# Will this change to a Trainium2 kernel pass its check?

The kernel runs 3 model parts in a row (cnx2, whispe, mpt1b) on the 8 cores of one Trainium2 chip. It is written with Tile and Bass and kept as a source tree under src/, which a build step joins into one file. The check builds it, runs it in the instruction-level simulator with the race detector on, and compares the outputs with a reference. The source before the change passes.

## The change

~~~diff
--- a/src/common/root.py
+++ b/src/common/root.py
@@ -24,8 +24,9 @@
                 cc.remote_dma(places[rank, h], src[starts[h]:starts[h] + 16 * tiles, :], remote_sem=sem, pid=to.peer_pid, routing_id=to.peer_routing_id, dma_engine_mask=few(to.peer_dma_mask, engines))
             if rank == 0:
                 cc.wait_inc(sem, 16 * engines, acquire=[buf[:, :]])
-    def store(self, name, out):
+    def store(self, name, out, after):
         first, tiles, _ = PARTS[name]
+        self.g.nc.sync.keepalive_nop([self.g.nc.sync.lower_ap(after[:])])
         for arm in self.g.tc.SwitchCoreId([mybir.EngineType.SP], n=128):
             if arm.logical % 8 == 0:
                 self.g.nc.sync.dma_start(out=out[first:first + 128 * tiles, :], in_=self.bufs[name][:, :])
--- a/src/schedule.py
+++ b/src/schedule.py
@@ -49,19 +49,18 @@
         fold(g, s)
         columns(g, s, t["rows2"], config2.N_COLS, b[0], t["cols2"])
     st.issue("load.residual", load1.residual(g), queue=g.nc.scalar)
-    st.issue("load.K0", g.K[:4] + load2.qkv_weights(g))
+    st.issue("load.K0", g.K[:4] + load2.qkv_weights(g), after=[t["h12"]])
     consts.selections(g.nc, t, L)
     qkv3.slope_bias(g)
     with L.section("cnx2.up") as s:
         mix3.clear_weights(g, s)
         grn.sizes(g, s, b[7], up(g, s))
     grn.send(g)
-    st.issue("load.wq", g.w3[:1] + g.K[4:7] + g.wo2)
+    st.issue("load.wq", g.w3[:1] + g.K[4:7])
     with L.section("cnx2.gap2") as s:
-        flip(g, s, 0)
-        flip(g, s, 1)
+        for c in range(3):
+            flip(g, s, c)
         columns(g, s, t["rows3"], 16, b[1], t["cols3"])
-        warm(g, s, 4, b[7], t["wdn1"])
     for c in range(3):
         with L.section(f"cnx2.down{c}") as s:
             ready = None
@@ -70,6 +69,7 @@
                 act_table(g, ACT.Exp)
             down1.down(g, s, c, ready)
         down1.send(g, c)
+    st.issue("load.K7", [g.K[7], (t["wo2a"], g.wo2[0][1][:2])], sent=[t["yp12"]])
     with L.section("cnx2.owned") as s:
         down1.down(g, s, 3, only=0)
         m = merge(g, s, False, b[6])
@@ -86,11 +86,10 @@
         g.ex.gather(t["yA"][:, h, :], t["y0"][64 * h:64 * h + 16, :], "R i c -> S (R i) c")
     with L.section("whispe.gap") as s:
         down1.down(g, s, 3, only=1, ring="down1 rest")
-        for c in range(2, 7):
+        for c in range(3, 8):
             flip(g, s, c)
         fold3(g, s, "q")
-    down1.send(g, 3)
-    st.issue("load.o2", g.mlp2, sent=[t["hs2b"]])
+    st.issue("load.o2", [(t["wo2a"], g.wo2[0][1][2:]), g.wo2[1]], sent=[t["hs2b"]])
     a = g.attention = Attention(g)
     with L.section("whispe.first") as s:
         m_q, m_k, m_v = qkv(g, s)
@@ -106,7 +105,7 @@
         a.keep(s, 0)
     a.send_first()
     g.root.collect("y0", t["y0"], 4)
-    st.issue("load.w3", g.w3[1:2] + g.K[7:] + g.V[:7] + g.w3[2:], after=[t["rmixA"]])
+    st.issue("load.w3", g.mlp2 + g.w3[1:2], after=[t["rmixA"]])
 def first_rows(g):
     t, b, st, L, a = g.t, g.banks, g.stream, g.lanes, g.attention
     with L.section("whispe.attend") as s:
@@ -172,17 +171,15 @@
     with L.section("whispe.normB") as s:
         m = oproj(g, s, False, b[4])
         m, _ = pair_norm(g, s, "_B", b[4][:], t["zB"], b[4], config2.EPS, [m], keep=t["x2B"])
-        merge(g, s, True, b[7])
         to_mlp = t["zB"], pair_blocks, (b[5], b[6]), [((t["hsBa"], t["hsBb"]), t["cols2"], config2.COL_GM, config2.COL_BM)], ([m], [m])
         to_channels(g, s, *to_mlp, chunks=(0,))
     with L.section("whispe.normB2") as s:
         to_channels(g, s, *to_mlp, chunks=(1,))
     for c in "ab":
         g.ex.gather(t["hm" + c][:], t["hsB" + c][:], "R p k c -> S p R k c")
-    with L.section("mpt1b.gap") as s:
-        act_table(g, ACT.Exp)
-        flip(g, s, 7, ring="late", dve_too=False)
-    st.issue("load.V", g.V[7:] + load3.out_weights(g), after=[t["hmb"]])
+    down1.send(g, 3)
+    act_table(g, ACT.Exp)
+    st.issue("load.V", g.w3[2:] + g.V + load3.out_weights(g), sent=[t["hsBb"]])
 def next_token(g):
     t, b, L = g.t, g.banks, g.lanes
     with L.section("mpt1b.queries") as s:
@@ -190,7 +187,6 @@
         m, _ = pair_norm(g, s, "_3", t["y1A"][:], t["z3"], t["y1A"], config3.EPS, [m])
         m = qkv3.channels(g, s, b[1:3], [m])
         qkv3.queries(g, s, b[0], m)
-    g.root.collect("y0B", t["y0B"], 4)
     with L.section("mpt1b.scores") as s:
         m_w = fold3(g, s, "v")
         m = scores(g, s, b[1], b[2])
@@ -204,11 +200,11 @@
         with L.section(f"whispe.down{c}") as s:
             mlp.down(g, s, c)
         mlp.send(g, c)
-    for n in ("y0", "y0B"):
-        g.root.store(n, g.outs[0])
     with L.section("mpt1b.mix") as s:
+        merge(g, s, True, b[7])
         mix3.mix(g, s, b[0], b[2], b[6], m)
     mix3.send(g)
+    g.root.collect("y0B", t["y0B"], 4)
 def end(g):
     t, b, L = g.t, g.banks, g.lanes
     with L.section("mpt1b.residual") as s:
@@ -220,6 +216,8 @@
     with L.section("mpt1b.project") as s:
         out3.project(g, s, b[0])
     out3.send(g)
+    for n in ("y0", "y0B"):
+        g.root.store(n, g.outs[0], t["y11"])
     for c in range(2):
         g.root.store_gathered(f"y1{c}", g.outs[1])
     with L.section("mpt1b.finish") as s:
~~~

## Review

The diff moves weight loads, flips, sends and the merge of bank 7. How does src/schedule.py, up to line 80, order these stages before the change?

~~~text
$ cat -n src/schedule.py | sed -n '1,80p'
1	from src.cnx2 import down as down1, grn, load as load1, norm as norm1
2	from src.cnx2.conv import conv
3	from src.cnx2.fold import fold
4	from src.cnx2.merge import merge
5	from src.cnx2.up import up
6	from src.common import consts
7	from src.common.consts import ACT
8	from src.common.norm import pair_norm
9	from src.common.order import Ring
10	from src.common.transpose import columns, pair_blocks, to_channels
11	from src.common.warm import act_table, warm
12	from src.mpt1b import config as config3, load as load3, mix as mix3, out as out3, qkv as qkv3
13	from src.mpt1b.cache import flip
14	from src.mpt1b.fold import fold as fold3
15	from src.mpt1b.scores import scores
16	from src.whispe import config as config2, load as load2, mlp, mlp_first
17	from src.whispe.attend import Attention
18	from src.whispe.oproj import oproj
19	from src.whispe.qkv import qkv
20	def run(g):
21	    b = g.banks
22	    g.rings = {"flip": Ring(*b[3:7]), "late": Ring(b[3], b[7]), "down1": Ring(*b[0:6]), "down1 rest": Ring(b[1], b[2]), "down2": Ring(*(b[i] for i in (2, 4, 5, 7, 0, 3, 6)))}
23	    begin(g)
24	    layer_1(g)
25	    enter_whispe(g)
26	    first_rows(g)
27	    own_rows(g)
28	    next_token(g)
29	    end(g)
30	def begin(g):
31	    nc, t, st = g.nc, g.t, g.stream
32	    st.issue("load.window", load1.window(g))
33	    st.issue("load.vectors1", load1.vectors(g), queue=nc.scalar)
34	    consts.identities(nc, t, g.lanes)
35	    with g.lanes.section("begin.warm") as s:
36	        warm(g, s, 3, g.banks[5], t["brows"], by="ones")
37	    st.issue("load.up1", load1.up_weights(g))
38	    g.K, g.V = load3.cache(g, "K"), load3.cache(g, "V")
39	    g.wo2, g.mlp2, g.w3 = load2.out_weights(g), load2.mlp(g), load3.weights(g)
40	    st.issue("load.down1", load1.down_weights(g) + load2.vectors(g) + load2.bias_rows(g) + load3.vectors(g))
41	def layer_1(g):
42	    t, b, st, L = g.t, g.banks, g.stream, g.lanes
43	    with L.section("cnx2.rows") as s:
44	        act_table(g, ACT.Gelu_apprx_tanh)
45	        norm1.channels(g, s, norm1.norm(g, s, conv(g, s)))
46	    norm1.send(g)
47	    with L.section("cnx2.gap") as s:
48	        warm(g, s, 14, b[7], t["wup1a"])
49	        fold(g, s)
50	        columns(g, s, t["rows2"], config2.N_COLS, b[0], t["cols2"])
51	    st.issue("load.residual", load1.residual(g), queue=g.nc.scalar)
52	    st.issue("load.K0", g.K[:4] + load2.qkv_weights(g))
53	    consts.selections(g.nc, t, L)
54	    qkv3.slope_bias(g)
55	    with L.section("cnx2.up") as s:
56	        mix3.clear_weights(g, s)
57	        grn.sizes(g, s, b[7], up(g, s))
58	    grn.send(g)
59	    st.issue("load.wq", g.w3[:1] + g.K[4:7] + g.wo2)
60	    with L.section("cnx2.gap2") as s:
61	        flip(g, s, 0)
62	        flip(g, s, 1)
63	        columns(g, s, t["rows3"], 16, b[1], t["cols3"])
64	        warm(g, s, 4, b[7], t["wdn1"])
65	    for c in range(3):
66	        with L.section(f"cnx2.down{c}") as s:
67	            ready = None
68	            if c == 0:
69	                ready = grn.scale(g, s)
70	                act_table(g, ACT.Exp)
71	            down1.down(g, s, c, ready)
72	        down1.send(g, c)
73	    with L.section("cnx2.owned") as s:
74	        down1.down(g, s, 3, only=0)
75	        m = merge(g, s, False, b[6])
76	        m, _ = pair_norm(g, s, "_2", b[6][:], t["z2"], b[6], config2.EPS, [m], keep=t["y0"])
77	        to_whispe = t["z2"], pair_blocks, (b[7], b[0]), [((t["hs2a"], t["hs2b"]), t["cols2"], config2.COL_GA, config2.COL_BA)], ([m], [m])
78	        to_channels(g, s, *to_whispe, chunks=(0,))
79	    with L.section("cnx2.owned2") as s:
80	        to_channels(g, s, *to_whispe, chunks=(1,))
~~~

Lines 41 to 80 show load.K0 at line 52, two flips at 61 and 62 and the down1 stages. The tail of src/schedule.py matters because the merge of bank 7 and the root stores move there. Which lines from 161 on follow the moved merge, collect and store statements?

~~~text
$ cat -n src/schedule.py | sed -n '161,235p'
161	        a.value(s, 7)
162	        a.keep(s, 6)
163	        a.keep(s, 7)
164	    a.send()
165	def own_rows(g):
166	    t, b, st, L = g.t, g.banks, g.stream, g.lanes
167	    with L.section("whispe.owned") as s:
168	        warm(g, s, 6, b[4], t["wdn2"])
169	        fold3(g, s, "k")
170	        mlp_first.owned(g, s, b[0])
171	    mlp_first.send_owned(g)
172	    with L.section("whispe.normB") as s:
173	        m = oproj(g, s, False, b[4])
174	        m, _ = pair_norm(g, s, "_B", b[4][:], t["zB"], b[4], config2.EPS, [m], keep=t["x2B"])
175	        merge(g, s, True, b[7])
176	        to_mlp = t["zB"], pair_blocks, (b[5], b[6]), [((t["hsBa"], t["hsBb"]), t["cols2"], config2.COL_GM, config2.COL_BM)], ([m], [m])
177	        to_channels(g, s, *to_mlp, chunks=(0,))
178	    with L.section("whispe.normB2") as s:
179	        to_channels(g, s, *to_mlp, chunks=(1,))
180	    for c in "ab":
181	        g.ex.gather(t["hm" + c][:], t["hsB" + c][:], "R p k c -> S p R k c")
182	    with L.section("mpt1b.gap") as s:
183	        act_table(g, ACT.Exp)
184	        flip(g, s, 7, ring="late", dve_too=False)
185	    st.issue("load.V", g.V[7:] + load3.out_weights(g), after=[t["hmb"]])
186	def next_token(g):
187	    t, b, L = g.t, g.banks, g.lanes
188	    with L.section("mpt1b.queries") as s:
189	        m = mlp_first.total(g, s)
190	        m, _ = pair_norm(g, s, "_3", t["y1A"][:], t["z3"], t["y1A"], config3.EPS, [m])
191	        m = qkv3.channels(g, s, b[1:3], [m])
192	        qkv3.queries(g, s, b[0], m)
193	    g.root.collect("y0B", t["y0B"], 4)
194	    with L.section("mpt1b.scores") as s:
195	        m_w = fold3(g, s, "v")
196	        m = scores(g, s, b[1], b[2])
197	        m = *m, qkv3.values(g, s, b[3], m_w)
198	        act_table(g, ACT.Gelu_apprx_tanh)
199	        for n, bank in enumerate((b[4], b[5], b[7], b[1])):
200	            if n == 3:
201	                L.pe.wait(*m)
202	            mlp.up(g, s, n, bank)
203	    for c in range(3):
204	        with L.section(f"whispe.down{c}") as s:
205	            mlp.down(g, s, c)
206	        mlp.send(g, c)
207	    for n in ("y0", "y0B"):
208	        g.root.store(n, g.outs[0])
209	    with L.section("mpt1b.mix") as s:
210	        mix3.mix(g, s, b[0], b[2], b[6], m)
211	    mix3.send(g)
212	def end(g):
213	    t, b, L = g.t, g.banks, g.lanes
214	    with L.section("mpt1b.residual") as s:
215	        out3.residual(g, s, (b[1], b[3]))
216	    for c in range(2):
217	        with L.section(f"whispe.total{c}") as s:
218	            mlp.total(g, s, c, b[6])
219	        g.root.gather(f"y1{c}", t[f"y1{c}"])
220	    with L.section("mpt1b.project") as s:
221	        out3.project(g, s, b[0])
222	    out3.send(g)
223	    for c in range(2):
224	        g.root.store_gathered(f"y1{c}", g.outs[1])
225	    with L.section("mpt1b.finish") as s:
226	        out3.finish(g, s)
227	    out3.store(g)
~~~

Lines 161 to 227 show that merge at line 175, collect at 193 and stores at 207 and 208 all move. Which file in src holds the placement code?

~~~text
$ grep -rnE 'def issue|class Stream|class Root|class Ring|keepalive_nop|def flip|def merge|def out_weights|def send|place\(|offset' src
src/mpt1b/mix.py:38:def send(g):
src/mpt1b/cache.py:3:def flip(g, s, c, ring="flip", dve_too=True):
src/mpt1b/load.py:14:def out_weights(g):
src/mpt1b/out.py:18:def send(g):
src/cnx2/down.py:13:def send(g, c):
src/cnx2/norm.py:26:def send(g):
src/cnx2/grn.py:21:def send(g):
src/cnx2/merge.py:3:def merge(g, s, rest, bank):
src/common/arena.py:26:    def place(self, name, region, at, shape, dtype):
src/common/arena.py:32:        return self.nc.alloc_sbuf_tensor_at(name, shape, dtype, offset=self.base + start + at)
src/common/arena.py:34:        return {n: self.place(n, *where) for n, where in plan.items()}
src/common/stream.py:3:class Stream:
src/common/stream.py:12:    def issue(self, name, loads, after=(), sent=(), queue=None):
src/common/stream.py:18:                    queue.keepalive_nop([queue.lower_ap(t[:]) for t in after])
src/common/order.py:16:class Ring:
src/common/root.py:11:class Root:
src/whispe/mlp.py:21:def send(g, c):
src/whispe/mlp_first.py:29:def send(g):
src/whispe/mlp_first.py:43:def send_owned(g):
src/whispe/attend.py:78:    def send_first(self):
src/whispe/attend.py:81:    def send(self):
src/whispe/load.py:16:def out_weights(g):
src/build.py:20:    return SRC.parent / (module.replace(".", "/") + ".py")
src/build.py:47:        self.prefix = "" if name == "src.main" else name.removeprefix("src.").replace(".", "_") + "__"
src/build.py:89:            self.edits.append((n.lineno, n.col_offset, n.end_col_offset, new))
src/build.py:95:                self.edit(n.lineno, n.col_offset, n.id, new)
src/build.py:103:                        self.edits.append((a.lineno, a.col_offset, a.end_col_offset, f"{a.name} as {self.prefix}{short}"))
src/build.py:105:                        self.edits.append((a.lineno, a.col_offset, a.end_col_offset, f"{a.name}, {short} as {self.prefix}{short}"))
src/build.py:108:            self.edits.append((n.lineno, n.col_offset, n.end_col_offset, "global " + ", ".join(self.prefix + x for x in n.names)))
src/build.py:112:            self.edit(n.lineno, line.index(n.name.encode(), line.index(b"class " if isinstance(n, ast.ClassDef) else b"def ", n.col_offset) + 4), n.name, self.prefix + n.name)
src/build.py:181:    def place(name):
src/build.py:186:                place(x)
src/build.py:191:            place(name)
src/build.py:195:        where.append((len(out), name.replace(".", "/") + ".py"))
~~~

The matches place memory planning in src/common/arena.py. The memory plan decides whether the earlier or later loads meet bytes of other tiles. Where does src/common/arena.py place regions, and which names does it hold?

~~~text
$ cat -n src/common/arena.py | sed -n '1,60p'
1	from concourse import mybir
2	SIZE = 212480
3	REGIONS, _at = {}, 0
4	for _name, _bytes in (
5	    ("const", 8192),
6	    ("wa", 16384),
7	    ("wb", 38912),
8	    ("ks", 32768),
9	    ("kt", 32768),
10	    ("d", 14336),
11	    ("h1", 12288),
12	    ("hd", 8192),
13	    ("yr", 12288),
14	    ("s1", 12544),
15	    ("s2", 23808),
16	):
17	    REGIONS[_name] = (_at, _bytes)
18	    _at += _bytes
19	assert _at <= SIZE, _at
20	class Arena:
21	    def __init__(self, nc, stack):
22	        self.nc = nc
23	        stack.enter_context(nc.sbuf_tensor("arena", [128, SIZE], mybir.dt.uint8))
24	        self.base = nc.sbuf_base - SIZE
25	        self.banks = [stack.enter_context(nc.psum_tensor(f"bank{i}", [128, 512], mybir.dt.float32)) for i in range(8)]
26	    def place(self, name, region, at, shape, dtype):
27	        size = mybir.dt.size(dtype)
28	        for n in shape[1:]:
29	            size *= n
30	        start, room = REGIONS[region]
31	        assert at % 32 == 0 and at + size <= room, (name, at, size, room)
32	        return self.nc.alloc_sbuf_tensor_at(name, shape, dtype, offset=self.base + start + at)
33	    def place_all(self, plan):
34	        return {n: self.place(n, *where) for n, where in plan.items()}
~~~

The arena has regions const, wa, wb, ks, kt, d, h1, hd, yr, s1 and s2 whose tiles are placed by offset, so by design tiles share bytes. Which tiles share each region, and at what offsets, in the plans of src?

~~~text
$ grep -rnE '\("(wa|wb|ks|kt|d|h1|hd|yr|s1|s2|const)", ' src
src/mpt1b/plan.py:4:    **{f"K{c}": ("ks", 4096 * c, [128, PER, 2, 128], BF) for c in range(CHUNKS)},
src/mpt1b/plan.py:5:    **{f"V{c}": ("ks", 4096 * c, [128, PER, 2, 128], BF) for c in range(CHUNKS)},
src/mpt1b/plan.py:6:    **{f"KT{c}": ("kt", 4096 * c, [128, PER, 2, 2, 64], BF) for c in range(CHUNKS)},
src/mpt1b/plan.py:7:    "wq3": ("wa", 0, [128, 16, 256], BF), "wk3": ("wa", 8192, [128, 16, 256], BF), "wv3": ("d", 0, [128, 16, 256], BF),
src/mpt1b/plan.py:8:    "wo3": ("yr", 0, [128, 16, 2, 128], BF),
src/mpt1b/plan.py:9:    "rmix3": ("h1", 8192, [128, 8, 128], BF), "ry2": ("hd", 0, [128, 8, 128], BF),
src/mpt1b/plan.py:10:    "z3": ("s1", 0, [128, 512], BF),
src/mpt1b/plan.py:11:    "h3a": ("s1", 1024, [128, 4, 64], BF), "h3b": ("s1", 1536, [128, 4, 64], BF),
src/mpt1b/plan.py:12:    "qT3": ("s1", 3072, [128, 128], BF), "prod3": ("s1", 3328, [128, 128], F32), "vT3": ("s1", 3840, [128, 128], F32),
src/mpt1b/plan.py:13:    "S3": ("s1", 4352, [128, 128], F32), "T3": ("s1", 4864, [128, 129], F32), "P3": ("s1", 5408, [128, 128], BF),
src/mpt1b/plan.py:14:    "D3": ("s1", 5920, [128, 128], BF), "mix3": ("s1", 6176, [128, 128], BF), "pT3": ("s1", 11584, [128, 2, 64, 2], BF),
src/mpt1b/plan.py:15:    "o3": ("s1", 6432, [128, 128], BF), "y1r": ("s1", 6944, [128, 1024], BF), "y2": ("s1", 8992, [128, 1024], BF),
src/mpt1b/plan.py:16:    "rows3": ("const", 7424, [16, 128], BF), "mxT": ("s1", 11520, [128, 1], F32), "smT": ("s1", 11552, [128, 1], F32),
src/cnx2/plan.py:4:    "wup1a": ("wa", 0, [128, 4, 512], BF), "wup1b": ("wa", 4096, [128, 4, 512], BF), "wdn1": ("wa", 8192, [128, 4, 1024], BF),
src/cnx2/plan.py:5:    "xw": ("hd", 0, [124, 1024], BF), "hid1": ("hd", 2048, [128, 4, 768], BF),
src/cnx2/plan.py:6:    "diag": ("d", 0, [128, 56, 128], BF),
src/cnx2/plan.py:7:    **{f"{n}1{c}": (region, 2048 * tiles[0], [128, len(tiles), 1024], BF) for n, region in (("yp", "d"), ("yr", "yr")) for c, tiles in enumerate(CHUNKS)},
src/cnx2/plan.py:8:    **{f"h1{c}": ("h1", 4096 * c, [128, 8, 8, ROWS], BF) for c in range(OWN // ROWS)},
src/cnx2/plan.py:9:    "xT0": ("s1", 0, [128, 4, 102], BF), "xT1": ("s1", 832, [128, 4, 102], BF), "z1": ("s1", 1664, [96, 1024], BF),
src/cnx2/plan.py:10:    "hs1": ("s1", 3712, [128, OWN // ROWS, 8, ROWS], BF),
src/cnx2/plan.py:11:    "xr1": ("s1", 5248, [96, 1024], BF), "ls1": ("s1", 7296, [128, 1024], BF),
src/cnx2/plan.py:12:    "rows1": ("s1", 9344, [72, 128], BF), "move": ("s1", 9600, [128, 102], BF), "move32": ("s1", 11040, [128, 102], F32),
src/cnx2/plan.py:13:    "junk1": ("s1", 9856, [128, 256], BF),
src/cnx2/plan.py:14:    "st1": ("s1", 10624, [96, 2, 6], F32), "mv1": ("s1", 10688, [96, 2], F32), "rs1": ("s1", 10720, [96, 1], F32),
src/cnx2/plan.py:15:    "nm1": ("s1", 10752, [96, 1], F32), "sq1": ("s1", 12096, [128, 12], F32), "size1": ("s1", 10816, [128, 4], F32),
src/cnx2/plan.py:16:    "part1": ("s1", 10848, [128, 1], F32), "allp1": ("s1", 10880, [128, 1], F32), "mine1": ("s1", 9856 + 512, [1, 1], F32), "tot1": ("s1", 10912, [128, 4], F32),
src/cnx2/plan.py:17:    "inv1": ("s1", 10944, [128, 1], F32), "sc1": ("s1", 10976, [128, 4], F32), "gs1": ("s1", 11008, [128, 4], F32),
src/cnx2/plan.py:18:    "y0": ("s2", 0, [128, 512], BF), "y0B": ("s2", 1024, [64, 512], BF),
src/common/arena.py:5:    ("const", 8192),
src/common/arena.py:6:    ("wa", 16384),
src/common/arena.py:7:    ("wb", 38912),
src/common/arena.py:8:    ("ks", 32768),
src/common/arena.py:9:    ("kt", 32768),
src/common/arena.py:10:    ("d", 14336),
src/common/arena.py:11:    ("h1", 12288),
src/common/arena.py:12:    ("hd", 8192),
src/common/arena.py:13:    ("yr", 12288),
src/common/arena.py:14:    ("s1", 12544),
src/common/arena.py:15:    ("s2", 23808),
src/common/root.py:5:PLAN = {"land_y10": ("kt", 0, [128, 2, 1024], BF), "land_y11": ("kt", 4096, [128, 2, 1024], BF)}
(66 lines in all)
~~~

The first 40 matches show wv3 on region d at 0 with the yp1 tiles, wo3 on yr at 0 with the yr1 tiles, V over K in ks, and land_y10 on kt. Where do the src/whispe tiles of the moved loads and the merge lie?

~~~text
$ grep -rnE '"(wa|wb|ks|kt|d|h1|hd|yr|s1|s2|const)", |CHUNKS =|OWN_ROWS|^ROWS|^OWN' src/whispe
src/whispe/config.py:4:CHUNKS = ((0, 1), (2,), (3,))
src/whispe/plan.py:5:    "wqkv2": ("wb", 0, [128, 3, 8, 128], BF), "wo2a": ("wb", 6144, [128, 4, 1024], BF), "wo2b": ("wb", 14336, [128, 4, 1024], BF),
src/whispe/plan.py:6:    "wup2": ("wb", 22528, [128, 8, 512], BF), "wdn2": ("wb", 30720, [128, 4, 1024], BF),
src/whispe/plan.py:7:    **{f"{n}2{c}": ("wb", at + 2048 * tiles[0], [128, len(tiles), 1024], BF) for n, at in (("yp", 6144), ("yr", 14336)) for c, tiles in enumerate(CHUNKS)},
src/whispe/plan.py:8:    "h2a": ("h1", 0, [128, 8, 4, 64], BF), "h2b": ("h1", 4096, [128, 8, 4, 64], BF),
src/whispe/plan.py:9:    "hma": ("h1", 0, [128, 8, 4, 64], BF), "hmb": ("h1", 4096, [128, 8, 4, 64], BF),
src/whispe/plan.py:10:    "yA": ("h1", 8192, [128, 2, 512], BF), "rmixA": ("h1", 10240, [128, 8, 64], BF), "rmix": ("h1", 11264, [128, 8, 64], BF),
src/whispe/plan.py:11:    "rypAa": ("hd", 4096, [128, 256], BF), "rypAb": ("hd", 4608, [128, 256], BF), "rsA": ("hd", 5120, [128, 512], BF),
src/whispe/plan.py:12:    "hid2": ("d", 8192, [128, 4, 512], BF),
src/whispe/plan.py:13:    "rows2": ("s1", 12288, [48, 128], BF),
src/whispe/plan.py:14:    "z2": ("s2", 2048, [128, 512], BF), "zA": ("s2", 3072, [128, 512], BF), "zB": ("s2", 2048, [128, 512], BF),
src/whispe/plan.py:15:    "hs2a": ("s2", 4096, [128, 4, 64], BF), "hs2b": ("s2", 4608, [128, 4, 64], BF),
src/whispe/plan.py:16:    "qT": ("s2", 5120, [128, 512], BF), "kT": ("s2", 6144, [128, 512], BF), "v2": ("s2", 7168, [128, 4, 128], BF),
src/whispe/plan.py:17:    **{f"Pw{i}": ("s2", at, [128, 512], BF) for i, at in enumerate((8192, 9216, 19072, 20096))},
src/whispe/plan.py:18:    "PT0": ("s2", 10240, [128, 4, 128], BF), "PT1": ("s2", 11264, [128, 4, 128], BF),
src/whispe/plan.py:19:    "mixA": ("s2", 12288, [128, 64], BF), "mixT": ("s2", 12416, [128, 8, 4, 16], BF), "x2A": ("s2", 13440, [128, 512], F32),
src/whispe/plan.py:20:    "hAa": ("s2", 15488, [128, 4, 64], BF), "hAb": ("s2", 16000, [128, 4, 64], BF), "hidA": ("s2", 16512, [128, 4, 64], BF),
src/whispe/plan.py:21:    "ypAa": ("s2", 17024, [128, 256], BF), "ypAb": ("s2", 17536, [128, 256], BF), "sA": ("s2", 3072, [16, 512], BF), "y1A": ("s2", 18048, [128, 512], BF),
src/whispe/plan.py:22:    "x2B": ("s2", 19072, [128, 512], F32), "hsBa": ("s2", 21120, [128, 4, 64], BF), "hsBb": ("s2", 21632, [128, 4, 64], BF),
src/whispe/plan.py:23:    "y10": ("s2", 22144, [128, 512], BF), "y11": ("s2", 2048, [128, 512], BF),
src/whispe/plan.py:24:    **{n: (*where, F32) for n, where in stats_plan(("_2", "_A", "_3", "_B"), "s2", 23168).items()},
src/whispe/plan.py:25:    **{f"{n}{2 * r + i}": (region, at + 64 * j + 32 * i, [128, 1], F32) for r, (region, at) in enumerate((("s2", 23680), ("s1", 12160))) for j, n in enumerate(("mx", "sm")) for i in range(2)},
~~~

The whispe plan puts yp2 and yr2 over wo2a and wo2b in wb, and hid2 on d at 8192. Hazards opened: hid2, wv3 or wo3 landing on yp13 or yr13 before down1.send or merge. What are the cnx2 CHUNKS, and who touches yp1 and yr1?

~~~text
$ grep -rnE 'yp1|yr1|CHUNKS|hid1|y0B|"hid2"|"wv3"|"wo3"|wo2a|wo2b' src
src/mpt1b/config.py:4:CHUNKS = 8
src/mpt1b/config.py:5:PER = 64 // CHUNKS
src/mpt1b/plan.py:2:from src.mpt1b.config import CHUNKS, PER
src/mpt1b/plan.py:4:    **{f"K{c}": ("ks", 4096 * c, [128, PER, 2, 128], BF) for c in range(CHUNKS)},
src/mpt1b/plan.py:5:    **{f"V{c}": ("ks", 4096 * c, [128, PER, 2, 128], BF) for c in range(CHUNKS)},
src/mpt1b/plan.py:6:    **{f"KT{c}": ("kt", 4096 * c, [128, PER, 2, 2, 64], BF) for c in range(CHUNKS)},
src/mpt1b/plan.py:7:    "wq3": ("wa", 0, [128, 16, 256], BF), "wk3": ("wa", 8192, [128, 16, 256], BF), "wv3": ("d", 0, [128, 16, 256], BF),
src/mpt1b/plan.py:8:    "wo3": ("yr", 0, [128, 16, 2, 128], BF),
src/mpt1b/load.py:2:from src.mpt1b.config import CHUNKS, OUT_COLS, PER
src/mpt1b/load.py:7:    for c in range(CHUNKS):
src/mpt1b/load.py:16:    return [(g.t["wo3"], [(g.t["wo3"][:, k:k + 8, q, :], src[q][:, k:k + 8, :]) for k in (0, 8) for q in range(2)])]
src/mpt1b/qkv.py:47:    s.done(m, t["wv3"], t["h3a"], t["h3b"], bank)
src/mpt1b/out.py:13:            m = nc.tensor.matmul(bank[64 * q:64 * q + 64, :128], t["rmix3"][:, k // 2, (k % 2) * 64:(k % 2) * 64 + 64], t["wo3"][:, k, q, :], start=(k == 0), stop=(k == 15))
src/mpt1b/out.py:15:    s.done(m, t["rmix3"], t["wo3"], bank)
src/cnx2/down.py:1:from src.cnx2.config import CHUNKS
src/cnx2/down.py:5:    for n, tile in enumerate(CHUNKS[c]):
src/cnx2/down.py:10:        hid, at = t["hid1"], 128 * tile
src/cnx2/down.py:11:        m = tile_sums(g, s, lambda k: hid[:, k, at:at + 128], t["wdn1"], g.rings[ring], (t[f"yp1{c}"], n))
src/cnx2/down.py:14:    g.ex.scatter(g.t[f"yr1{c}"][:], g.t[f"yp1{c}"][:], "R (S i) t c -> S (R i) t c", sizes={"i": 16})
src/cnx2/grn.py:37:        hid = t["hid1"][:, :, 128 * first:128 * (first + n)]
src/cnx2/grn.py:41:        s.done(k_d, t["hid1"], sc)
src/cnx2/grn.py:42:        s.done(k_a, t["hid1"], sc)
src/cnx2/config.py:7:CHUNKS = ((0, 1), (2,), (3,), (4, 5))
src/cnx2/merge.py:1:from src.cnx2.config import CHUNKS
src/cnx2/merge.py:9:        for n, tile in enumerate(CHUNKS[c]):
src/cnx2/merge.py:10:            terms.append((lambda h, k=tile: t["sel"][:, k, :rows], lambda h, cols, c=c, n=n: t[f"yr1{c}"][:, n, cols]))
src/cnx2/merge.py:11:    used = [x] + [t[n] for n in ("ident", "pick", "brows", "sel")] + [t[f"yr1{c}"] for c in chunks]
src/cnx2/merge.py:15:        s.done(L.act.mark(nc.scalar.copy(t["y0B"][:], bank[:64, :])), bank, t["y0B"])
src/cnx2/plan.py:1:from src.cnx2.config import CHUNKS, OWN, ROWS
src/cnx2/plan.py:5:    "xw": ("hd", 0, [124, 1024], BF), "hid1": ("hd", 2048, [128, 4, 768], BF),
src/cnx2/plan.py:7:    **{f"{n}1{c}": (region, 2048 * tiles[0], [128, len(tiles), 1024], BF) for n, region in (("yp", "d"), ("yr", "yr")) for c, tiles in enumerate(CHUNKS)},
src/cnx2/plan.py:18:    "y0": ("s2", 0, [128, 512], BF), "y0B": ("s2", 1024, [64, 512], BF),
src/cnx2/plan.py:20:ARRIVALS = (*(f"h1{c}" for c in range(OWN // ROWS)), "allp1", "yr10", "yr11", "yr12", "yr13")
src/cnx2/up.py:7:    hid, sq, n = t["hid1"], t["sq1"], 8 * ROWS
src/schedule.py:193:    g.root.collect("y0B", t["y0B"], 4)
src/schedule.py:207:    for n in ("y0", "y0B"):
src/common/root.py:4:PARTS = {"y0": (0, 4, (0, 64)), "y0B": (512, 2, (0, 32)), "y10": (0, 2, (0, 64)), "y11": (256, 2, (32, 96))}
src/common/root.py:14:        self.bufs = {n: g.nc.dram_tensor(f"root_{n}", [128 * PARTS[n][1], 1024], BF) for n in ("y0", "y0B")}
src/whispe/config.py:4:CHUNKS = ((0, 1), (2,), (3,))
src/whispe/mlp.py:3:from src.whispe.config import CHUNKS, COL_UP, ROW_DOWN, tile_of
(52 lines in all)
~~~

Chunk 3 is tiles 4 and 5, so yp13 starts at 8192 in d, where hid2 starts too, and yr13 starts at 8192 in yr, where wo3 (128 by 16 by 2 by 128 in BF, from 0) ends. Which yr1 chunks, bank and x does merge read when rest is true?

~~~text
$ cat -n src/cnx2/merge.py | sed -n '1,25p'
1	from src.cnx2.config import CHUNKS
2	from src.common.partials import add_terms
3	def merge(g, s, rest, bank):
4	    t, L, nc = g.t, g.lanes, g.nc
5	    rows, at, chunks = (32, 64, (3,)) if rest else (64, 0, (0, 1, 2))
6	    x = t["xr1"]
7	    terms = [(lambda h: t["ident"][:96, at:at + rows], lambda h, cols: x[:, cols]), (lambda h: t["pick"][:, 0, :rows], lambda h, cols: t["brows"][:, cols])]
8	    for c in chunks:
9	        for n, tile in enumerate(CHUNKS[c]):
10	            terms.append((lambda h, k=tile: t["sel"][:, k, :rows], lambda h, cols, c=c, n=n: t[f"yr1{c}"][:, n, cols]))
11	    used = [x] + [t[n] for n in ("ident", "pick", "brows", "sel")] + [t[f"yr1{c}"] for c in chunks]
12	    m = add_terms(g, s, bank, [slice(rows * h, rows * h + rows) for h in range(2)], terms, used)
13	    if rest:
14	        L.act.wait(m)
15	        s.done(L.act.mark(nc.scalar.copy(t["y0B"][:], bank[:64, :])), bank, t["y0B"])
16	    return m
~~~

merge with rest true reads yr13 and also xr1 (lines 6 and 7), and xr1 is 96 by 1024 in BF at s1 5248, thus to 7296, over T3, P3, D3, mix3, o3 and y1r there. Does src/mpt1b/scores.py write T3, P3 and D3 in mpt1b.scores, ahead of the moved merge?

~~~text
$ cat -n src/mpt1b/scores.py | sed -n '1,60p'
1	from src.common import softmax
2	from src.common.consts import ALU
3	from src.mpt1b.config import PAST, PER, SCALE
4	def scores(g, s, b_s, b_t):
5	    t, L, nc = g.t, g.lanes, g.nc
6	    pe, act, dve, pool = L.all
7	    S, T, P, D, mx, sm = (t[n] for n in ("S3", "T3", "P3", "D3", "mxT", "smT"))
8	    caches = [t[f"KT{c}"] for c in range(8)]
9	    for h in range(2):
10	        for b in range(64):
11	            c = h * 64 + b
12	            m = nc.tensor.matmul(b_s[:, c:c + 1], caches[b // PER][:, b % PER, h, :, :].rearrange("p q s -> p (q s)"), t["qT3"][:, c:c + 1], start=True, stop=True)
13	    dve.wait(pe.mark(m))
14	    for h in range(2):
15	        c = slice(h * 64, h * 64 + 64)
16	        m = dve.mark(nc.vector.tensor_scalar(S[:, c], b_s[:, c], SCALE, t["bias3"][:, h:h + 1], ALU.mult, ALU.add))
17	    s.done(m, S, b_s, t["bias3"])
18	    nc.tensor.matmul(b_t[:, PAST:PAST + 1], t["prod3"][:], t["ones32"][:, 0:1], start=True, stop=True)
19	    pe.wait(m)
20	    m = pe.mark(nc.tensor.transpose(b_t[:, :PAST], S[:], t["ident32"][:]))
21	    s.done(m, *caches, t["qT3"], t["prod3"], t["ones32"], t["ident32"], S, b_s, b_t)
22	    m = softmax.largest(g, mx, b_t[:, :PAST + 1], m)
23	    s.done(m, mx, b_t)
24	    m = softmax.exponentials(g, T, b_t[:, :PAST + 1], mx, sm, m)
25	    s.done(m, T, mx, sm, b_t)
26	    softmax.inverse(g, sm, m)
27	    m_w = dve.mark(nc.vector.tensor_scalar_mul(P[:], T[:, :PAST], sm[:, 0:1]))
28	    m_d = dve.mark(nc.vector.tensor_scalar(D[:], t["ident"][:], T[:, PAST:PAST + 1], sm[:, 0:1], ALU.mult, ALU.mult))
29	    s.done(m_w, P)
30	    s.done(m_d, D, T, sm, t["ident"])
31	    return m_w, m_d
~~~

Lines 24 to 28 of scores.py write T3, P3 and D3 in mpt1b.scores, before the moved merge reads xr1: T3 ends at 4864 plus 516, P3 fills 5408 to 5664, both past 5248. What do docs say about reads of tensors whose bytes another tensor has since written, on alloc_sbuf_tensor_at placements?

~~~text
$ grep -rnE 'alloc_sbuf_tensor_at|another tensor|other tensor|[Uu]ninitiali|bad read|poison|shadow' docs
(library or docs, not printed)
~~~

Which lines of docs tell how the simulator reports reads of SBUF bytes last written by a different tensor?

~~~text
$ grep -rnE 'last wrote|last written|conflicting with|different.{0,12}tensor|NaN.fill|filled with NaN|simulator (raises|checks|reports|tracks)' docs
(library or docs, not printed)
~~~

How does add_terms turn each term into a read?

~~~text
$ grep -rnE 'def add_terms|terms|tile_critical|def section|def done|self\.table|def mark|def wait|def flip|ring\.|rings\[|def take|def next' src/common
src/common/partials.py:5:        at, bank = ring.take(L.pe)
src/common/partials.py:11:        ring.give(at, m)
src/common/partials.py:15:def add_terms(g, s, bank, places, terms, tensors):
src/common/partials.py:17:    for n, (lhs, rhs) in enumerate(terms):
src/common/partials.py:19:            m = nc.tensor.matmul(bank[rows, :], lhs(h), rhs(h, slice(512 * h, 512 * h + 512)), start=(n == 0), stop=(n == len(terms) - 1))
src/common/stream.py:15:        with self.tc.tile_critical(name=name, done=table):
src/common/order.py:5:    def mark(self, inst):
src/common/order.py:9:    def wait(self, *marks):
src/common/order.py:19:    def take(self, lane):
src/common/order.py:28:        self.table, self.tail, self.settled, self.read = {}, [], settled, {}
src/common/order.py:29:    def done(self, mark, *tensors):
src/common/order.py:34:            self.table.setdefault((lane.sem, n - lane.base), []).extend(t[:] for t in tensors)
src/common/order.py:48:    def section(self, name):
src/common/order.py:50:        with self.tc.tile_critical(name=name, done=s.table):
~~~

partials.py line 19 multiplies each term's rhs into the bank, so the first merge term reads all columns of xr1. The hazard that likely fires is xr1 read by the moved merge after scores wrote over its bytes. Does the simulator report a read of bytes now owned by T3 and P3?

## Verdict

1. The change moves merge(rest) from whispe.normB to mpt1b.mix, down1.send(3) behind the hm gathers, and shifts loads, flips, collect and stores.
2. merge.py lines 6 and 7 make xr1 its first term; partials.py line 19 reads all its columns. xr1 lies in s1 at 5248, 96 by 1024 BF, to 7296. T3 starts at 4864 with 129 F32 and ends at 5380; P3 fills 5408 to 5664, D3 5920 to 6176.
3. Before, schedule.py line 175 read xr1 ahead of mpt1b.scores. Now scores.py lines 24 to 28 write T3, P3 and D3 first. schedule.py line 201 makes PE wait for P3 and D3 before the fourth mlp.up, so the later merge on PE certainly reads overwritten bytes. So part of xr1's data is gone.
4. Closed: yr13 starts at 8192 in yr, where wo3 ends; left to the run: yp13 shares hid2's bytes.
5. The foreign read of xr1 is likely reported as a bad read.

Forecast: bad read.

## The check

~~~text
tile_stack_cnx2_whispe_mpt1b.py: 40 modules, 1376 lines
E   concourse.bass_interp.WorkerFailure: Worker process crashed during simulation: 1 (exit code 1), 2 (exit code 1), 3 (exit code 1), 4 (exit code 1), 5 (exit code 1), 6 (exit code 1), 7 (exit code 1), 8 (exit code 1)
E   Worker 1 raised RuntimeError: Attempt to read data for sbuf tensor timed_kernel/xr1_134 (id: 47) accessed memory that's potentially conflicting with
E     - timed_kernel/T3_264 (debug: Some(OpDebugInfo(OpDebugInfoData { op_name: None, tensorizer_id: None, filename: Some("tile_stack_cnx2_whispe_mpt1b.py"), lineno: Some(35), bass_funcname: Some("common_arena__Arena.place"), kernel_name: Some("test_tile_stack_cnx2_whispe_mpt1b:timed_kernel"), 
E     - timed_kernel/P3_265 (debug: Some(OpDebugInfo(OpDebugInfoData { op_name: None, tensorizer_id: None, filename: Some("tile_stack_cnx2_whispe_mpt1b.py"), lineno: Some(35), bass_funcname: Some("common_arena__Arena.place"), kernel_name: Some("test_tile_stack_cnx2_whispe_mpt1b:timed_kernel"), 
E     - timed_kernel/D3_266 (debug: Some(OpDebugInfo(OpDebugInfoData { op_name: None, tensorizer_id: None, filename: Some("tile_stack_cnx2_whispe_mpt1b.py"), lineno: Some(35), bass_funcname: Some("common_arena__Arena.place"), kernel_name: Some("test_tile_stack_cnx2_whispe_mpt1b:timed_kernel"), 
E    [len(self.mem_ids) = 189]
E   caused by RuntimeError: in instruction I-2712: OpDebugInfo(OpDebugInfoData { op_name: None, tensorizer_id: None, filename: Some("tile_stack_cnx2_whispe_mpt1b.py"), lineno: Some(328), bass_funcname: Some("common_partials__add_terms"), kernel_name: Some("test_tile_stack_cnx2_whispe_mpt1b:timed_kernel"), 
E   (The other workers' errors are in this exception's `raised`, and on stderr.)
1 failed
~~~

## Finding the cause

The check reported the read of xr1 in add_terms as conflicting with T3, P3 and D3, so the bad read was met. diag fills d to 14336, while yp1 and hid2 end at 12288, which leaves 2048 bytes past them. Which lines of src place tiles in d or use diag?

~~~text
$ grep -rnE '"d"|diag' src
src/mpt1b/plan.py:7:    "wq3": ("wa", 0, [128, 16, 256], BF), "wk3": ("wa", 8192, [128, 16, 256], BF), "wv3": ("d", 0, [128, 16, 256], BF),
src/cnx2/plan.py:6:    "diag": ("d", 0, [128, 56, 128], BF),
src/cnx2/plan.py:7:    **{f"{n}1{c}": (region, 2048 * tiles[0], [128, len(tiles), 1024], BF) for n, region in (("yp", "d"), ("yr", "yr")) for c, tiles in enumerate(CHUNKS)},
src/cnx2/conv.py:5:def diagonals(g, k):
src/cnx2/conv.py:9:        out, tap = t["diag"][:, k * TAPS + j, :], t["cols1"][:, COL_TAPS + j * 8 + k:COL_TAPS + j * 8 + k + 1]
src/cnx2/conv.py:25:    m_diag = [diagonals(g, k) for k in range(2)]
src/cnx2/conv.py:35:    m_diag += [diagonals(g, k) for k in range(2, 8)]
src/cnx2/conv.py:38:        pe.wait(m_x[k // 4], *m_diag[k])
src/cnx2/conv.py:41:            m = nc.tensor.matmul(o, xT[k // 4][:, k % 4, j:j + OWN], t["diag"][:, k * TAPS + j, :], start=(j == 0), stop=(j == TAPS - 1))
src/cnx2/conv.py:45:    s.last(pe, t["diag"], t["xw"], t["move"], t["ident"], t["cols1"], b[0], b[6])
src/cnx2/conv.py:46:    s.last(dve, t["move32"], t["move"], t["diag"])
src/cnx2/conv.py:48:        s.last(lane, t["diag"])
src/common/arena.py:10:    ("d", 14336),
src/whispe/plan.py:12:    "hid2": ("d", 8192, [128, 4, 512], BF),
~~~

Region d holds diag, yp1, wv3 and hid2, and conv.py lines 45 to 48 show diag last used in the conv section, so bytes 12288 to 14336 lie free after it. Where do the other operands of the merge, sel, pick, ident and brows, lie, and do tiles share them?

~~~text
$ grep -rnE 'const"|"(sel|pick|brows|ident)": |"yr"|"s2", (0|1024)' src
src/mpt1b/plan.py:8:    "wo3": ("yr", 0, [128, 16, 2, 128], BF),
src/mpt1b/plan.py:16:    "rows3": ("const", 7424, [16, 128], BF), "mxT": ("s1", 11520, [128, 1], F32), "smT": ("s1", 11552, [128, 1], F32),
src/cnx2/plan.py:7:    **{f"{n}1{c}": (region, 2048 * tiles[0], [128, len(tiles), 1024], BF) for n, region in (("yp", "d"), ("yr", "yr")) for c, tiles in enumerate(CHUNKS)},
src/cnx2/plan.py:18:    "y0": ("s2", 0, [128, 512], BF), "y0B": ("s2", 1024, [64, 512], BF),
src/common/arena.py:5:    ("const", 8192),
src/common/arena.py:13:    ("yr", 12288),
src/common/consts.py:10:    "ident": ("const", 0, [128, 128], BF), "ident32": ("const", 256, [128, 128], F32), "ones": ("const", 768, [128, 128], BF),
src/common/consts.py:11:    "mean4096": ("const", 1024, [128, 128], F32), "pick": ("const", 1536, [128, 4, 64], BF),
src/common/consts.py:12:    "sel": ("const", 2560, [128, 6, 64], BF), "eps": ("const", 3328, [128, 2], F32),     "selrow": ("const", 3392, [128, 2, 128], BF), "ones32": ("const", 3904, [128, 1], F32), "halves": ("const", 7200, [128, 2, 16], BF), "mod16": ("const", 7296, [128, 16], F32),
src/common/consts.py:13:    "cols1": ("const", 3936, [128, 72], F32), "cols2": ("const", 4224, [128, 48], F32), "cols3": ("const", 4416, [128, 16], F32),
src/common/consts.py:14:    "bias3": ("const", 4480, [128, 2], F32), "dist3": ("const", 4512, [128, 1], F32), "slope3": ("const", 4544, [128, 2], BF),
src/common/consts.py:15:    "brows": ("const", 4576, [128, 1024], BF), "power": ("const", 6624, [128, 2], F32),
src/whispe/plan.py:7:    **{f"{n}2{c}": ("wb", at + 2048 * tiles[0], [128, len(tiles), 1024], BF) for n, at in (("yp", 6144), ("yr", 14336)) for c, tiles in enumerate(CHUNKS)},
src/whispe/plan.py:18:    "PT0": ("s2", 10240, [128, 4, 128], BF), "PT1": ("s2", 11264, [128, 4, 128], BF),
~~~

sel, pick, ident and brows lie apart in const, y0B alone at s2 1024, and yr13 past wo3, so xr1 is the operand named as lost. The patch puts its 2048 bytes at d 12288, past yp1 and hid2. Does the changed schedule pass with xr1 there?

The message names a read of xr1 in add_terms that finds bytes last written through T3, P3 and D3. In src/cnx2/plan.py line 11 xr1 fills s1 from 5248 to 7296; in src/mpt1b/plan.py lines 13 and 14 T3 runs from 4864 to 5380, P3 from 5408 to 5664 and D3 from 5920 to 6176. scores.py lines 24 to 28 write them in mpt1b.scores. The change moved merge(g, s, True, b[7]) from whispe.normB into mpt1b.mix, after those writes, so add_terms (partials.py line 19) multiplies the residual term that merge.py line 7 lists too late. Region d holds 14336 bytes: diag uses all of them until conv ends, but yp1 and hid2 end at 12288, so 2048 bytes stay free for xr1, which is loaded after conv.

~~~diff
--- a/src/cnx2/plan.py
+++ b/src/cnx2/plan.py
@@ -8,7 +8,7 @@
     **{f"h1{c}": ("h1", 4096 * c, [128, 8, 8, ROWS], BF) for c in range(OWN // ROWS)},
     "xT0": ("s1", 0, [128, 4, 102], BF), "xT1": ("s1", 832, [128, 4, 102], BF), "z1": ("s1", 1664, [96, 1024], BF),
     "hs1": ("s1", 3712, [128, OWN // ROWS, 8, ROWS], BF),
-    "xr1": ("s1", 5248, [96, 1024], BF), "ls1": ("s1", 7296, [128, 1024], BF),
+    "xr1": ("d", 12288, [96, 1024], BF), "ls1": ("s1", 7296, [128, 1024], BF),
     "rows1": ("s1", 9344, [72, 128], BF), "move": ("s1", 9600, [128, 102], BF), "move32": ("s1", 11040, [128, 102], F32),
     "junk1": ("s1", 9856, [128, 256], BF),
     "st1": ("s1", 10624, [96, 2, 6], F32), "mv1": ("s1", 10688, [96, 2], F32), "rs1": ("s1", 10720, [96, 1], F32),
~~~

The build should accept the placement, Tile should order the load of xr1 behind the last use of diag, and the late merge should then read intact residual rows. The check likely passes, since sel, pick, ident, brows, yr13 and y0B were found on bytes of their own.

~~~text
tile_stack_cnx2_whispe_mpt1b.py: 40 modules, 1376 lines
Relative error of output 0 in the simulator: 2.859e-03
Relative error of output 1 in the simulator: 4.538e-03
Relative error of output 2 in the simulator: 5.964e-03
1 passed
~~~

## Why

src/cnx2/plan.py placed xr1 in region s1 from 5248 to 7296, on bytes that src/mpt1b/plan.py also gives in part to T3 (4864 to 5380), P3 (5408 to 5664) and D3 (5920 to 6176). The change moved merge(g, s, True, b[7]) from whispe.normB to mpt1b.mix, after mpt1b.scores, where scores.py writes those three tiles. The first run stopped in add_terms on a read of xr1, and its message names T3, P3 and D3. The patch moved xr1 alone, to d at 12288, and the check passed with the change in place.

In these versions the rest merge failed when it read xr1 after scores had written over part of its bytes, and held when it read xr1 before those writes or from bytes that those three tiles do not share.

Read before the verdict: src/schedule.py:1-80, src/schedule.py:161-235, src/common/arena.py:1-60, src/cnx2/merge.py:1-25, src/mpt1b/scores.py:1-60.
